# Will this change to a Trainium2 kernel pass its check?

The kernel runs 3 model parts in a row (beit, qwen317, starcoder3) on the 8 cores of one Trainium2 chip. It is written with Tile and Bass and kept as a source tree under src/, which a build step joins into one file. The check builds it, runs it in the instruction-level simulator with the race detector on, and compares the outputs with a reference. The source before the change passes.

## The change

~~~diff
--- a/src/common/mlp.py
+++ b/src/common/mlp.py
@@ -2,7 +2,7 @@
 from src.common.kit import ACT, BF
 CHUNKS, CHUNK = 3, 256
 SEMS = ("m_o", "m_u", "m_s", "m_h", "m_t", "m_e", "m_d", "m_ed", "m_ea", "p_sent")
-REMOTE = ("p_in0", "p_in1", "p_in2", "p_in3")
+REMOTE = ("p_in0", "p_in1", "p_in2", "p_in3", "p_last")
 ROWS = [("m_hid", (128, 2, 6, 128), BF), ("m_silu", (128, 2, CHUNK), BF)]
 FIRST_BANK = 2
 def order_dve(k, M, a):
@@ -67,6 +67,13 @@
             engine.activation(out, ps, ACT.Copy).then_inc(s["m_ea"], 1)
         else:
             engine.tensor_copy(out, ps).then_inc(s["m_ed"], 1)
+def down_pool_in_two(k, M, a):
+    nc, s, n, half = k.nc.gpsimd, k.sem, M.first + M.chunks * a, M.chunks // 2
+    for lo, hi, landed in ((0, half, f"p_in{M.half + a}"), (half, M.chunks, "p_last")):
+        nc.wait_ge(s["m_ed"], n // 2 + (hi + 1) // 2)
+        nc.wait_ge(s["m_ea"], n // 2 + hi // 2)
+        at = slice(lo * 512, hi * 512)
+        exchange.scatter(k, k.sb(M.recv)[:, a, at], k.sb(M.part)[:, a, at], "R (S q) c -> S (R q) c", landed, "p_sent")
 def down_pool(k, M, a):
     nc, s, n = k.nc.gpsimd, k.sem, M.first + M.chunks * (a + 1)
     nc.wait_ge(s["m_ed"], n // 2)
--- a/src/main.py
+++ b/src/main.py
@@ -73,9 +73,10 @@
             third.act(k)
             third.dve(k)
             third.pool(k)
+        with tc.If(rank == 0):
+            store(k, 0, [nc.sync])
         with tc.tile_critical(name="last", done={(end4, 1): k.memory(fourth.USED)}):
             fourth.run(k)
         with tc.If(rank == 0):
-            store(k, 0, [nc.sync, nc.scalar])
             store(k, 1, [nc.sync, nc.scalar])
 
--- a/src/qwen/config.py
+++ b/src/qwen/config.py
@@ -1,8 +1,5 @@
 T, D, DH, FF = 256, 2048, 128, 768
 TILES, FT, MT = T // 128, D // 128, FF // 128
-HALF = D // 2
 EPS = 1e-6
 SCALE = 0.088388348
-MASKED = -1e30
-COLS = 2
 
--- a/src/sections/fourth.py
+++ b/src/sections/fourth.py
@@ -2,7 +2,7 @@
 from src.star import mlp as s_mlp
 FIRST_USED = ("y2_sb1",)
 USED = ("spread", "s_recv", "s_res", "s_y2", *FIRST_USED)
-SENDS = {"a_sent": 5, "h_sent": 2, "d_sent": 5, "y_sent": 4, "p_sent": 6, "sent": 4}
+SENDS = {"a_sent": 5, "h_sent": 2, "d_sent": 5, "y_sent": 4, "p_sent": 7, "sent": 4}
 def run(k):
     s_mlp.sum_pe(k, 1)
     s_mlp.rows_dve(k, 1)
--- a/src/sections/third.py
+++ b/src/sections/third.py
@@ -23,7 +23,7 @@
     mlp.down_dve(k, S, 1)
 def pool(k):
     s_mlp.rows_pool(k, 0)
-    mlp.down_pool(k, S, 1)
+    mlp.down_pool_in_two(k, S, 1)
     k.nc.gpsimd.nop().then_inc(k.sem["end5"], 1)
 def sp(k):
     exchange.first_waits(k, k.nc.sync, {"y2_in0": 1})
--- a/src/star/mlp.py
+++ b/src/star/mlp.py
@@ -42,6 +42,8 @@
     nc.wait_ge(s[f"p_in{2 + a}"], exchange.LANDED)
     nc.wait_ge(*((s["z_y"], 1) if a else (s["f_rows"], 4)))
     for j in range(8):
+        if a and j == 4:
+            nc.wait_ge(s["p_last"], exchange.LANDED)
         sel = k.sb("spread")[:, 112 - 16 * j : 240 - 16 * j]
         mm = nc.matmul(k.bank(3)[:, 0:BLOCK], sel, recv[:, j * BLOCK : (j + 1) * BLOCK], start=j == 0, stop=j == 7)
     mm.then_inc(s["z_p"], 1)
--- a/src/star/norm.py
+++ b/src/star/norm.py
@@ -1,7 +1,7 @@
 from src.common import exchange, rows
 from src.common.consts import column
 from src.common.counts import ROOT_STAR, STAT_STAR
-from src.common.kit import ACT, ADD, FREE, MUL, SUB
+from src.common.kit import ACT, ADD, FREE, MAX, MUL, SUB
 from src.star.config import D, FT, WRAP
 SEMS = ("f_p", "f_d", "f_sq", "f_x", "f_rows")
 REMOTE = ("h3_in0", "h3_in1", "y1_in")
@@ -15,7 +15,7 @@
     nc, s, y1 = k.nc.vector, k.sem, k.sb("q_y1T")[:, a, 0:256]
     nc.wait_ge(s["f_p"], 3 * a + 1)
     nc.tensor_tensor(y1, k.bank(3)[:, 0:256], k.sb("q_x1T")[:, a, :], ADD).then_inc(s["f_d"], 1)
-    nc.wait_ge(s["f_d"], 8 * a + 1)
+    nc.wait_ge(s["f_d"], 9 * a + 1)
     tok = k.sb("r_tok")[:, a, :].rearrange("p (h s q) -> p s h q", h=2, q=16)
     halves = y1.rearrange("p (h n q) -> p h q n", h=2, q=16)
     nc.tensor_reduce(tok[:, 0, :, :], halves, axis=FREE, op=ADD)
@@ -23,7 +23,7 @@
     nc.tensor_reduce(tok[:, 1, :, :], k.sb("r_sq")[:, a, :].rearrange("p (h n q) -> p h q n", h=2, q=16), axis=FREE, op=ADD).then_inc(s["stat"], 1)
 def out_act(k, a):
     nc, s = k.nc.scalar, k.sem
-    nc.wait_ge(s["f_d"], 8 * a + 1)
+    nc.wait_ge(s["f_d"], 9 * a + 1)
     nc.activation(k.sb("r_sq")[:, a, :], k.sb("q_y1T")[:, a, 0:256], ACT.Square).then_inc(s["f_sq"], 1)
 def order_dve(k, a):
     nc, s, y1 = k.nc.vector, k.sem, k.sb("q_y1T")[:, a, :]
@@ -60,13 +60,15 @@
     mean, sq, var = (k.sb("s_mom")[:, a, n * 16 : (n + 1) * 16] for n in range(3))
     nc.wait_ge(s["f_p"], 3 * a + 2)
     nc.tensor_scalar(mean, ps[:, 256:272], 1.0 / D, 0.0, MUL, ADD).then_inc(s["f_d"], 1)
-    nc.wait_ge(s["f_d"], 8 * a + 2)
+    nc.wait_ge(s["f_d"], 9 * a + 2)
     nc.tensor_tensor(sq, mean, mean, MUL).then_inc(s["f_d"], 1)
-    nc.wait_ge(s["f_d"], 8 * a + 3)
+    nc.wait_ge(s["f_d"], 9 * a + 3)
     nc.scalar_tensor_tensor(var, ps[:, 272:288], 1.0 / D, sq, MUL, SUB).then_inc(s["f_d"], 1)
+    nc.wait_ge(s["f_d"], 9 * a + 4)
+    nc.tensor_scalar(var, var, 0.0, 0.0, MAX, ADD).then_inc(s["f_d"], 1)
 def root_act(k, a):
     nc, s = k.nc.scalar, k.sem
-    nc.wait_ge(s["f_d"], 8 * a + 4)
+    nc.wait_ge(s["f_d"], 9 * a + 5)
     nc.activation(k.sb("r_rs")[:, a, :], k.sb("s_mom")[:, a, 32:48], ACT.Sqrt, bias=k.sb("eps5")[:]).then_inc(s["root"], 1)
 def norm_dve(k, a):
     nc, s, rs, y1 = k.nc.vector, k.sem, k.sb("r_rs")[:, a, :], k.sb("q_y1T")[:, a, 0:256]
@@ -75,16 +77,16 @@
     nc.wait_ge(s["root"], ROOT_STAR + a + 1)
     nc.reciprocal(rs, rs).then_inc(s["flip"], 1)
     nc.wait_ge(s["flip"], ROOT_STAR + a + 1)
-    nc.wait_ge(s["f_d"], 8 * a + 5)
+    nc.wait_ge(s["f_d"], 9 * a + 6)
     nc.tensor_tensor(rows.tiles(t), rows.tiles(t), rows.each_tile(rs, WRAP), MUL).then_inc(s["f_d"], 1)
-    nc.wait_ge(s["f_d"], 8 * a + 6)
+    nc.wait_ge(s["f_d"], 9 * a + 7)
     for lo, hi in ((0, WRAP), (WRAP, FT)):
         gain = rows.each_token(column(k, "starcoder3_g_m", lo, hi - lo), hi - lo)
         op = nc.tensor_tensor(rows.tiles(g[:, lo * 16 : hi * 16]), rows.tiles(t[:, 0 : (hi - lo) * 16]), gain, MUL)
     op.then_inc(s["f_d"], 1)
-    nc.wait_ge(s["f_d"], 8 * a + 7)
+    nc.wait_ge(s["f_d"], 9 * a + 8)
     nc.tensor_tensor(rows.tiles(h), rows.tiles(g), rows.each_token(column(k, "starcoder3_b_m", 0, FT), FT), ADD).then_inc(s["f_d"], 1)
 def norm_pool(k, a):
-    k.nc.gpsimd.wait_ge(k.sem["f_d"], 8 * a + 8)
+    k.nc.gpsimd.wait_ge(k.sem["f_d"], 9 * a + 9)
     exchange.spread(k, k.sb("s_h_all")[:, a, :, :], k.sb("s_h")[:, a, :], "R p c -> S p R c", f"h3_in{a}", "sent")
 
~~~

## Review

The diff splits the second pool send in src/common/mlp.py into two scatters with a new semaphore p_last, and raises p_sent to 7 in src/sections/fourth.py. This look asks who increments, waits on or declares the p_in, p_last and p_sent semaphores, and where REMOTE and SENDS are consumed.

~~~text
$ grep -rnE 'p_in|p_last|p_sent|REMOTE|SENDS|LANDED' src
src/qwen/qkv.py:10:    nc.wait_ge(k.sem[f"y_in{a}"], exchange.LANDED)
src/qwen/qkv.py:31:    nc.wait_ge(s[f"ss_in{a}"], exchange.LANDED)
src/qwen/oproj.py:8:REMOTE = ("o_in0", "o_in1", "h2_in0", "h2_in1")
src/qwen/oproj.py:35:    exchange.scatter(k, k.sb("q_recv_o")[:, a, :], k.sb("q_part")[:, a, :], "R (S q) c -> S (R q) c", f"o_in{a}", "p_sent")
src/qwen/oproj.py:38:    nc.wait_ge(s[f"o_in{a}"], exchange.LANDED)
src/main.py:33:REMOTE = [*b_attn.REMOTE, *b_oproj.REMOTE, *b_mlp.REMOTE, *b_tail.REMOTE, *q_oproj.REMOTE, *mlp.REMOTE, *s_norm.REMOTE, *s_mlp.REMOTE]
src/main.py:50:        k.sem = sems.take(tc, LOCAL, REMOTE)
src/sections/fourth.py:5:SENDS = {"a_sent": 5, "h_sent": 2, "d_sent": 5, "y_sent": 4, "p_sent": 6, "sent": 4}
src/sections/fourth.py:11:    for name, n in SENDS.items():
src/common/mlp.py:4:SEMS = ("m_o", "m_u", "m_s", "m_h", "m_t", "m_e", "m_d", "m_ed", "m_ea", "p_sent")
src/common/mlp.py:5:REMOTE = ("p_in0", "p_in1", "p_in2", "p_in3")
src/common/mlp.py:10:    nc.wait_ge(s[f"{M.arrived}{a}"], exchange.LANDED)
src/common/mlp.py:12:        nc.wait_ge(s["p_sent"], M.sent)
src/common/mlp.py:62:        engine.wait_ge(s["p_sent"], M.sent)
src/common/mlp.py:74:    exchange.scatter(k, k.sb(M.recv)[:, a, :], k.sb(M.part)[:, a, :], "R (S q) c -> S (R q) c", f"p_in{M.half + a}", "p_sent")
src/common/exchange.py:3:LANDED, SENT = 16, 16
src/beit/tail.py:7:REMOTE = ("y_in0", "y_in1", "ss_in0", "ss_in1", "y0_in")
src/beit/mlp.py:8:REMOTE = ("d_in0", "d_in1", "d_in2")
src/beit/mlp.py:16:        nc.wait_ge(s[f"h_in{p}"], exchange.LANDED)
src/beit/attn.py:7:REMOTE = ("a_in",)
src/beit/oproj.py:10:REMOTE = ("h_in0", "h_in1")
src/beit/oproj.py:16:    nc.wait_ge(s["a_in"], exchange.LANDED * TILES)
src/star/norm.py:7:REMOTE = ("h3_in0", "h3_in1", "y1_in")
src/star/norm.py:11:    nc.wait_ge(s[f"p_in{a}"], exchange.LANDED)
src/star/mlp.py:7:REMOTE = ("y2_in0", "y2_in1")
src/star/mlp.py:42:    nc.wait_ge(s[f"p_in{2 + a}"], exchange.LANDED)
src/star/load.py:21:    windows = (("m_u", 4), ("p_in0", 16)), (("m_u", 5),), (("m_u", 6),)
~~~

The grep showed the waits on p_sent at src/common/mlp.py lines 12 and 62, the scatter on p_in at line 74, and the reader's wait at src/star/mlp.py line 42. From the hunk of src/common/mlp.py, this look asks what M.first, M.chunks, M.half and M.sent mean in down_pe, down_dve and down_pool, and which engines fill M.part in what order.

~~~text
$ cat -n src/common/mlp.py | sed -n '1,76p'
1	from src.common import exchange, stream
2	from src.common.kit import ACT, BF
3	CHUNKS, CHUNK = 3, 256
4	SEMS = ("m_o", "m_u", "m_s", "m_h", "m_t", "m_e", "m_d", "m_ed", "m_ea", "p_sent")
5	REMOTE = ("p_in0", "p_in1", "p_in2", "p_in3")
6	ROWS = [("m_hid", (128, 2, 6, 128), BF), ("m_silu", (128, 2, CHUNK), BF)]
7	FIRST_BANK = 2
8	def order_dve(k, M, a):
9	    nc, s = k.nc.vector, k.sem
10	    nc.wait_ge(s[f"{M.arrived}{a}"], exchange.LANDED)
11	    if M.half and a:
12	        nc.wait_ge(s["p_sent"], M.sent)
13	    for g in range(M.tiles // 4):
14	        out = k.sb(f"{M.input}{a}")[:, 4 * g : 4 * g + 4, :].rearrange("p j (r q) -> p r j q", q=16)
15	        src = k.sb(M.gathered)[:, a, :, 64 * g : 64 * g + 64].rearrange("p r (j q) -> p r j q", q=16)
16	        nc.tensor_copy(out, src).then_inc(s["m_o"], 1)
17	def ordered(k, M, a, j):
18	    if j % 4 == 0:
19	        k.nc.tensor.wait_ge(k.sem["m_o"], M.order + M.tiles // 4 * a + j // 4 + 1)
20	def turn_pe(k, M, u):
21	    nc, s, n, a = k.nc.tensor, k.sem, M.unit + u, u // CHUNKS
22	    nc.wait_ge(s["m_h"], n + 1)
23	    nc.wait_ge(s["m_e"], n)
24	    if u % CHUNKS == 0:
25	        nc.wait_ge(s["m_ed"], (M.first + M.chunks * a) // 2)
26	    for m in range(2):
27	        t = nc.transpose(k.bank_bf(4)[:, m * 128 : (m + 1) * 128], k.sb("m_tok")[:, n % 2, m * 128 : (m + 1) * 128], k.sb("ident")[:])
28	    t.then_inc(s["m_t"], 1)
29	def turn_dve(k, M, u):
30	    nc, s, n, a, c = k.nc.vector, k.sem, M.unit + u, u // CHUNKS, u % CHUNKS
31	    nc.wait_ge(s["m_t"], n + 1)
32	    if c == 0 and M.half:
33	        nc.wait_ge(s["m_d"], M.before * (a + 1))
34	    nc.tensor_copy(k.sb("m_hid")[:, a, 2 * c : 2 * c + 2, :], k.bank_bf(4)[:, 0:CHUNK].rearrange("p (m t) -> p m t", m=2)).then_inc(s["m_e"], 1)
35	def down_pe(k, M, a, last_turn):
36	    nc, s = k.nc.tensor, k.sem
37	    for c in range(M.chunks):
38	        n = M.first + M.chunks * a + c
39	        if c >= 4:
40	            nc.wait_ge(s["m_ea" if c % 2 else "m_ed"], (n - 4) // 2 + 1)
41	        elif c == 0 and n:
42	            nc.wait_ge(s["m_ed"], n // 2)
43	            nc.wait_ge(s["m_ea"], n // 2)
44	        for m in range(6):
45	            if c == 0 and a == 0:
46	                stream.landed(k, nc, M.down_load + m)
47	            if c == 0 and m == 0:
48	                nc.wait_ge(s["m_e"], M.unit + CHUNKS * a + 2)
49	            if c == 0 and m == 4:
50	                last_turn()
51	                nc.wait_ge(s["m_e"], M.unit + CHUNKS * (a + 1))
52	            bank = FIRST_BANK if c == 0 else 4 + c % 4
53	            mm = nc.matmul(k.bank(bank), k.sb("m_hid")[:, a, m, :], k.sb(M.down)[:, m, c * 512 : (c + 1) * 512], start=m == 0, stop=m == 5)
54	        mm.then_inc(s["m_d"], 1)
55	def down_dve(k, M, a):
56	    empty(k, k.nc.vector, M, a, 0)
57	def down_act(k, M, a):
58	    empty(k, k.nc.scalar, M, a, 1)
59	def empty(k, engine, M, a, odd):
60	    s = k.sem
61	    if M.sent:
62	        engine.wait_ge(s["p_sent"], M.sent)
63	    for c in range(odd, M.chunks, 2):
64	        engine.wait_ge(s["m_d"], M.first + M.chunks * a + c + 1)
65	        out, ps = k.sb(M.part)[:, a, c * 512 : (c + 1) * 512], k.bank(4 + c % 4 if c else FIRST_BANK)
66	        if odd:
67	            engine.activation(out, ps, ACT.Copy).then_inc(s["m_ea"], 1)
68	        else:
69	            engine.tensor_copy(out, ps).then_inc(s["m_ed"], 1)
70	def down_pool(k, M, a):
71	    nc, s, n = k.nc.gpsimd, k.sem, M.first + M.chunks * (a + 1)
72	    nc.wait_ge(s["m_ed"], n // 2)
73	    nc.wait_ge(s["m_ea"], n // 2)
74	    exchange.scatter(k, k.sb(M.recv)[:, a, :], k.sb(M.part)[:, a, :], "R (S q) c -> S (R q) c", f"p_in{M.half + a}", "p_sent")
~~~

The lines gave the formula for every count but not the values: n is M.first + M.chunks * a in the diff's down_pool_in_two and M.first + M.chunks * (a + 1) in down_pool, the even chunks go to the vector engine and the odd to scalar, and p_sent is awaited at M.sent. From the name S in src/sections/third.py and the hunk of src/star/mlp.py, what are the star values, and which part of recv does each product of the reader take?

~~~text
$ cat -n src/star/mlp.py | sed -n '1,80p'
1	from src.common import exchange, stream
2	from src.common.kit import ACT, ADD
3	from src.common.mlp import CHUNK, CHUNKS, ordered
4	from src.star import load
5	from src.star.config import FT
6	SEMS = ("z_b", "z_p", "z_y")
7	REMOTE = ("y2_in0", "y2_in1")
8	BLOCK = 384
9	class M:
10	    arrived, gathered, input, tiles, order = "h3_in", "s_h_all", "s_hx", FT, 8
11	    down, down_load, part, recv = "s_wdown", load.WDOWN, "s_part", "s_recv"
12	    unit, half, first, chunks, sent = 6, 2, 8, 6, 64
13	    before = 4
14	def up_pe(k, u, halfway=None):
15	    nc, s, a, c, n = k.nc.tensor, k.sem, u // CHUNKS, u % CHUNKS, M.unit + u
16	    if a == 0:
17	        stream.landed(k, nc, load.WUP + c)
18	        stream.landed(k, nc, load.LATE)
19	    if u == 0:
20	        stream.landed(k, nc, load.BUP)
21	    nc.wait_ge(s["m_h"], n - 1)
22	    ps = k.bank(n % 2)[:, 0:CHUNK]
23	    nc.matmul(ps, k.sb("ones")[0:1, :], k.sb("s_bup")[0:1, c * CHUNK : (c + 1) * CHUNK], start=True, stop=False)
24	    for j in range(FT):
25	        ordered(k, M, a, j)
26	        if halfway and j == FT // 2:
27	            halfway()
28	        mm = nc.matmul(ps, k.sb(f"s_hx{a}")[:, j, :], k.sb("s_wup")[:, j, c * CHUNK : (c + 1) * CHUNK], start=False, stop=j == FT - 1)
29	    mm.then_inc(s["m_u"], 1)
30	def up_act(k, u):
31	    nc, s, n = k.nc.scalar, k.sem, M.unit + u
32	    nc.wait_ge(s["m_u"], n + 1)
33	    nc.wait_ge(s["m_t"], n - 1)
34	    nc.activation(k.sb("m_tok")[:, n % 2, :], k.bank(n % 2)[:, 0:CHUNK], ACT.Gelu_apprx_tanh).then_inc(s["m_h"], 1)
35	def bias_pool(k, a):
36	    nc, s = k.nc.gpsimd, k.sem
37	    stream.landed(k, nc, load.BDOWN)
38	    nc.wait_ge(s["f_rows"], 2 * a + 2)
39	    nc.tensor_tensor(k.sb("s_res")[:, a, :], k.sb("s_xr")[:, a, :], k.sb("s_bd")[:], ADD).then_inc(s["z_b"], 1)
40	def sum_pe(k, a):
41	    nc, s, recv = k.nc.tensor, k.sem, k.sb("s_recv")[:, a, :]
42	    nc.wait_ge(s[f"p_in{2 + a}"], exchange.LANDED)
43	    nc.wait_ge(*((s["z_y"], 1) if a else (s["f_rows"], 4)))
44	    for j in range(8):
45	        sel = k.sb("spread")[:, 112 - 16 * j : 240 - 16 * j]
46	        mm = nc.matmul(k.bank(3)[:, 0:BLOCK], sel, recv[:, j * BLOCK : (j + 1) * BLOCK], start=j == 0, stop=j == 7)
47	    mm.then_inc(s["z_p"], 1)
48	def rows_dve(k, a):
49	    nc, s = k.nc.vector, k.sem
50	    nc.wait_ge(s["z_b"], a + 1)
51	    nc.wait_ge(s["z_p"], a + 1)
52	    nc.tensor_tensor(k.sb("s_y2")[:, a, :], k.bank(3)[:, 0:BLOCK], k.sb("s_res")[:, a, :], ADD).then_inc(s["z_y"], 1)
53	def rows_pool(k, a):
54	    k.nc.gpsimd.wait_ge(k.sem["z_y"], a + 1)
55	    exchange.to_first(k, [(lambda rank: k.sb(f"y2_sb{a}")[:, rank, :], k.sb("s_y2")[:, a, :])], f"y2_in{a}")
~~~

M has first 8, chunks 6, half 2 and sent 64, so for a=1 n is 8+6=14, the split falls at 3*512=1536, and blocks 0 to 3 end at 4*384=1536. From the scatter call with slice at in the diff, and LANDED in src/common/exchange.py: how are landed and p_sent raised, does a half width change the counts, and what does to_first issue on which queue?

~~~text
$ cat -n src/common/exchange.py | sed -n '1,60p'
1	from concourse.replica_groups import get_dma_mask_from_physical, logical_to_physical_core_id
2	from src.common.kit import CORES
3	LANDED, SENT = 16, 16
4	ENGINES = (16, 16, 16, 16, 8, 8, 8, 8)
5	FIRST = sum(ENGINES)
6	def spread(k, out, src, pattern, landed, sent, **sizes):
7	    k.nc.gpsimd.remote_dma_broadcast_einops(out, src, k.sem[landed], k.sem[sent], repeat=pattern, sizes=sizes or None)
8	def scatter(k, out, src, pattern, landed, sent, **sizes):
9	    k.nc.gpsimd.remote_dma_broadcast_einops(out, src, k.sem[landed], k.sem[sent], rearrange=pattern, sizes=sizes or None)
10	def to_first(k, sends, landed):
11	    for arm in k.nc.gpsimd.switch_core_id(n=128):
12	        rank = arm.logical % CORES
13	        first = logical_to_physical_core_id(arm.logical - rank, arm.node_id_4)
14	        engines = get_dma_mask_from_physical(arm.pa.phys, first)
15	        assert engines.bit_count() == ENGINES[rank], (arm, rank)
16	        for out, src in sends:
17	            k.nc.gpsimd.remote_dma(out(rank), src, k.sem[landed], k.sem["first_sent"], pid=first % CORES, routing_id=arm.pa.rid, dma_engine_mask=engines)
18	def first_waits(k, engine, landed, sent=0):
19	    for arm in engine.switch_core_id(n=128):
20	        rank = arm.logical % CORES
21	        if sent:
22	            engine.wait_ge(k.sem["first_sent"], sent * ENGINES[rank])
23	        if rank == 0:
24	            for name, count in landed.items():
25	                engine.wait_ge(k.sem[name], count * FIRST)
26	        elif not sent:
27	            engine.nop()
~~~

scatter passes landed and p_sent once per call, and these lines show no width-dependent count; the amount that the library adds is still to be seen. From the hunk of src/main.py: what does store read and wait on, on which queues, which critical section frees fourth.USED, and does moving store(k, 0) ahead of the last critical section leave its order sound?

~~~text
$ cat -n src/main.py | sed -n '24,82p'
24	    spec = {f"beit_w_{n}": (None, ALL) for n in ("q", "k", "v", "up")}
25	    spec |= {f"beit_b_{n}": (ALL,) for n in ("q", "k", "v", "up")}
26	    spec |= {"beit_pos_bias": (ALL, None), "beit_w_down": (ALL, None)}
27	    spec |= {f"qwen317_w_{n}": (None, ALL) for n in ("q", "k", "v", "gate", "up")}
28	    spec |= {f"qwen317_w_{n}": (ALL, None) for n in ("o", "down")}
29	    spec |= {"starcoder3_w_up": (None, ALL), "starcoder3_b_up": (ALL,), "starcoder3_w_down": (ALL, None)}
30	    return spec
31	LOCAL = [*stream.names(), *counts.SEMS, *consts.SEMS, *b_load.SEMS, *b_fold.SEMS, *b_ln1.SEMS, *b_attn.SEMS, *b_oproj.SEMS, *b_mlp.SEMS, *b_tail.SEMS,
32	         *q_load.SEMS, *q_qkv.SEMS, *q_attn.SEMS, *q_oproj.SEMS, *mlp.SEMS, *s_norm.SEMS, *s_mlp.SEMS]
33	REMOTE = [*b_attn.REMOTE, *b_oproj.REMOTE, *b_mlp.REMOTE, *b_tail.REMOTE, *q_oproj.REMOTE, *mlp.REMOTE, *s_norm.REMOTE, *s_mlp.REMOTE]
34	def store(k, a, queues):
35	    out = k.outs[2][a * 128 : (a + 1) * 128, :].rearrange("(r q) (j c) -> j q r c", q=16, j=8)
36	    for j in range(8):
37	        queues[j % len(queues)].dma_start(out=out[j], in_=k.sb(f"y2_sb{a}")[16 * j : 16 * j + 16, :, :])
38	def tile_stack_beit_qwen317_starcoder3_kernel(tc, ins, outs):
39	    nc = tc.nc
40	    base = -(-nc.sbuf_base // 32) * 32
41	    with nc.sbuf_tensor([128, arena.SIZE], mybir.dt.uint8) as slab:
42	        plan = arena.Arena(nc, slab, base, arena.psum_tensor(nc))
43	        rows, end = arena.stack(CONSTS, *consts.rows())
44	        assert end <= W1, end
45	        for part in (rows, b_plan.plan(), q_plan.plan(), s_plan.plan()):
46	            plan.place(part)
47	        k = Kit(tc, ins, outs, plan)
48	        k.y0_all = nc.dram_tensor("y0_all", [640, 1024], BF)
49	        k.y1_all = nc.dram_tensor("y1_all", [256, 2048], BF)
50	        k.sem = sems.take(tc, LOCAL, REMOTE)
51	        used = [n for n in plan.tensors if n not in (*second.FIRST_USED, *third.FIRST_USED, *fourth.FIRST_USED)]
52	        end1, end2, end3, end4, end5 = (k.sem[f"end{n}"] for n in (1, 2, 3, 4, 5))
53	        with tc.tile_critical(name="attention", done={(end1, 1): k.memory(used)}):
54	            first.sp(k)
55	            first.pe(k)
56	            first.act(k)
57	            first.dve(k)
58	            first.pool(k)
59	        rank = nc.partition_id([mybir.EngineType.SP, mybir.EngineType.Activation])
60	        with tc.tile_critical(name="hidden", done={(end2, 1): k.memory(second.USED), (end2, 2): [k.y0_all[:, :], k.y1_all[:, :]]}):
61	            second.sp(k)
62	            second.pe(k)
63	            second.act(k)
64	            second.dve(k)
65	            second.pool(k)
66	        with tc.If(rank == 0):
67	            nc.sync.dma_start(out=outs[0][:, :], in_=k.y0_all[:, :], max_dma_last_dim=1024)
68	            nc.sync.dma_start(out=outs[1][:, :], in_=k.y1_all[:, :], max_dma_last_dim=1024)
69	        early = [n for n in third.USED if n != "y2_sb0"]
70	        with tc.tile_critical(name="third", done={(end5, 1): k.memory(early), (end3, 1): [k.sb("y2_sb0")[:]]}):
71	            third.sp(k)
72	            third.pe(k)
73	            third.act(k)
74	            third.dve(k)
75	            third.pool(k)
76	        with tc.tile_critical(name="last", done={(end4, 1): k.memory(fourth.USED)}):
77	            fourth.run(k)
78	        with tc.If(rank == 0):
79	            store(k, 0, [nc.sync, nc.scalar])
80	            store(k, 1, [nc.sync, nc.scalar])
~~~

With the diff, store 0 stands in an If between the critical sections third and last and issues its DMAs on nc.sync, and third frees y2_sb0 on end3 and its other tiles on end5. From the hunk of src/sections/third.py: which instruction raises end3 and end5, and what stands ahead of the split sends on the pool engine?

~~~text
$ cat -n src/sections/third.py | sed -n '1,35p'
1	from src.common import exchange, mlp
2	from src.star import mlp as s_mlp
3	S = s_mlp.M
4	FIRST_USED = ("s_y2", "y2_sb0")
5	USED = ("spread", "ident", "ones", "m_hid", "m_tok", "s_hx1", "s_bup", "s_wup", "s_wdown", "s_part", "s_recv", "s_res", *FIRST_USED)
6	def pe(k):
7	    s_mlp.up_pe(k, 3)
8	    s_mlp.up_pe(k, 4)
9	    mlp.turn_pe(k, S, 3)
10	    s_mlp.sum_pe(k, 0)
11	    s_mlp.up_pe(k, 5)
12	    mlp.turn_pe(k, S, 4)
13	    mlp.down_pe(k, S, 1, lambda: mlp.turn_pe(k, S, 5))
14	def act(k):
15	    for u in (3, 4, 5):
16	        s_mlp.up_act(k, u)
17	    mlp.down_act(k, S, 1)
18	def dve(k):
19	    mlp.turn_dve(k, S, 3)
20	    s_mlp.rows_dve(k, 0)
21	    mlp.turn_dve(k, S, 4)
22	    mlp.turn_dve(k, S, 5)
23	    mlp.down_dve(k, S, 1)
24	def pool(k):
25	    s_mlp.rows_pool(k, 0)
26	    mlp.down_pool(k, S, 1)
27	    k.nc.gpsimd.nop().then_inc(k.sem["end5"], 1)
28	def sp(k):
29	    exchange.first_waits(k, k.nc.sync, {"y2_in0": 1})
30	    k.nc.sync.nop().then_inc(k.sem["end3"], 1)
~~~

The printed lines 78 to 80 of main.py hold both stores after section last. From the hunk of src/sections/fourth.py: which engines does fourth.run use, what does it wait for with SENDS, which tiles does it claim, and which instruction raises end4 there?

~~~text
$ cat -n src/sections/fourth.py | sed -n '1,30p'
1	from src.common import exchange
2	from src.star import mlp as s_mlp
3	FIRST_USED = ("y2_sb1",)
4	USED = ("spread", "s_recv", "s_res", "s_y2", *FIRST_USED)
5	SENDS = {"a_sent": 5, "h_sent": 2, "d_sent": 5, "y_sent": 4, "p_sent": 6, "sent": 4}
6	def run(k):
7	    s_mlp.sum_pe(k, 1)
8	    s_mlp.rows_dve(k, 1)
9	    s_mlp.rows_pool(k, 1)
10	    sp = k.nc.sync
11	    for name, n in SENDS.items():
12	        sp.wait_ge(k.sem[name], n * exchange.SENT)
13	    exchange.first_waits(k, sp, {"y2_in1": 1}, sent=9)
14	    sp.nop().then_inc(k.sem["end4"], 1)
~~~

These two reads showed that fourth waits p_sent at 7*16 after the change, that end3 comes from an SP nop and end5 from a pool nop, and that sends follow rows_pool. From the hunks of src/star/norm.py and src/qwen/config.py, which other lines use f_d, import HALF, MASKED, COLS or MAX, or limit the semaphores that take hands out?

~~~text
$ grep -rnE '"f_d"|\b(HALF|MASKED|COLS|MAX)\b|def take|clear|alloc_sem|semaphore|first_sent|import config|config import \*' src
src/qwen/config.py:3:HALF = D // 2
src/qwen/config.py:6:MASKED = -1e30
src/qwen/config.py:7:COLS = 2
src/qwen/attn.py:1:from src.common.kit import ACT, ADD, FREE, MAX, MUL
src/qwen/attn.py:56:    nc.tensor_reduce(mx, k.bank(3)[:, 0:512].rearrange("p (g r) -> p g r", g=2)[:, :, 0 : 128 * (a + 1)], axis=FREE, op=MAX, negate=True).then_inc(s["q_sd"], 1)
src/common/kit.py:5:POW, MAX = mybir.AluOpType.pow, mybir.AluOpType.max
src/common/counts.py:1:SEMS = ("root", "flip", "stat", "sent", "first_sent", "end1", "end2", "end3", "end4", "end5")
src/common/consts.py:12:MASKED = -1e30
src/common/consts.py:36:    for n, (name, step, base, op, fill) in enumerate((("ident", -1, 0, differ, 1.0), ("flip", 1, -127, differ, 1.0), ("mask", -1, 0, least, MASKED))):
src/common/exchange.py:17:            k.nc.gpsimd.remote_dma(out(rank), src, k.sem[landed], k.sem["first_sent"], pid=first % CORES, routing_id=arm.pa.rid, dma_engine_mask=engines)
src/common/exchange.py:22:            engine.wait_ge(k.sem["first_sent"], sent * ENGINES[rank])
src/common/sems.py:2:def take(tc, local, remote):
src/common/sems.py:3:    sems = {name: tc.alloc_semaphore(name) for name in local}
src/common/sems.py:4:    sems |= {name: tc.alloc_semaphore(name, fresh=True) for name in remote}
src/beit/attn.py:4:from src.common.kit import ACT, FREE, MAX
src/beit/attn.py:50:            nc.tensor_reduce(k.sb("b_nmax")[:, n : n + 1], banks(k, n)[:, 0:640], axis=FREE, op=MAX, negate=True).then_inc(s["a_max"], 1)
src/beit/oproj.py:11:HALF = FT // 2
src/beit/oproj.py:22:            if n == 0 and j % HALF == 0:
src/beit/oproj.py:23:                stream.landed(k, nc, load.WO + j // HALF)
src/beit/oproj.py:29:        t = nc.transpose(k.bank(6 + j // HALF)[:, j % HALF * OWN : (j % HALF + 1) * OWN], k.sb("b_x1")[:, j * 128 : (j + 1) * 128], k.sb("ident32")[0:OWN, 0:OWN])
src/beit/oproj.py:30:        if j % HALF == HALF - 1:
src/beit/oproj.py:44:        if ready and j % HALF == 0:
src/beit/oproj.py:45:            nc.wait_ge(*ready[j // HALF])
src/beit/oproj.py:46:        t = nc.transpose(banks[j // HALF][:, j % HALF * OWN : (j % HALF + 1) * OWN], src[:, j * 128 : (j + 1) * 128], ident[0:OWN, 0:OWN])
src/beit/oproj.py:47:        if j % HALF == HALF - 1:
src/beit/oproj.py:53:    nc.tensor_copy(k.sb("b_mixT")[:, 0:HALF, :], k.bank_bf(0)[:, 0 : HALF * OWN].rearrange("p (j t) -> p j t", t=OWN)).then_inc(s["o_d"], 1)
src/beit/oproj.py:71:    for j in range(HALF):
src/beit/oproj.py:75:        src = k.bank(6 + h)[:, 0 : HALF * OWN].rearrange("p (j a q) -> p a j q", j=HALF, q=16)
src/beit/oproj.py:76:        out = k.sb("b_xbT")[:, :, h * HALF : (h + 1) * HALF, :]
src/beit/oproj.py:78:            bias = k.sb("b_bdl")[:, h * HALF : (h + 1) * HALF].unsqueeze(2).to_broadcast([128, HALF, 16])
src/beit/oproj.py:83:    nc.activation(k.sb("b_mixT")[:, HALF:FT, :], k.bank_bf(1)[:, 0 : HALF * OWN].rearrange("p (j t) -> p j t", t=OWN), ACT.Copy).then_inc(s["o_a"], 1)
src/beit/oproj.py:89:    for j in range(HALF):
src/beit/oproj.py:90:        nc.activation(k.sb("b_h2T")[:, HALF + j, :], k.bank_bf(5)[:, j * OWN : (j + 1) * OWN], ACT.Identity,
src/beit/oproj.py:91:                      bias=column(k, "beit_b_m", HALF + j), scale=column(k, "beit_g_m", HALF + j)).then_inc(s["o_a"], 1)
src/beit/oproj.py:94:        on_act = p * PIECE // HALF
src/beit/oproj.py:95:        k.nc.gpsimd.wait_ge(k.sem["o_a" if on_act else "o_d"], (p + 1) * PIECE - HALF + 2 if on_act else 15 + (p + 1) * PIECE)
src/star/norm.py:6:SEMS = ("f_p", "f_d", "f_sq", "f_x", "f_rows")
src/star/norm.py:17:    nc.tensor_tensor(y1, k.bank(3)[:, 0:256], k.sb("q_x1T")[:, a, :], ADD).then_inc(s["f_d"], 1)
src/star/norm.py:18:    nc.wait_ge(s["f_d"], 8 * a + 1)
src/star/norm.py:26:    nc.wait_ge(s["f_d"], 8 * a + 1)
(54 lines in all)
~~~

The grep stopped at 40 of 54 lines; no import of HALF, MASKED or COLS from the qwen config appears, kit.py line 5 defines MAX, and remote semaphores come from tc.alloc_semaphore with fresh=True. From the hunks of src/star/norm.py: do the increments of f_d reach 9 per pass, in order, and which later waits still use 8?

~~~text
$ cat -n src/star/norm.py | sed -n '1,80p'
1	from src.common import exchange, rows
2	from src.common.consts import column
3	from src.common.counts import ROOT_STAR, STAT_STAR
4	from src.common.kit import ACT, ADD, FREE, MUL, SUB
5	from src.star.config import D, FT, WRAP
6	SEMS = ("f_p", "f_d", "f_sq", "f_x", "f_rows")
7	REMOTE = ("h3_in0", "h3_in1", "y1_in")
8	ROWS, RES = 256, 384
9	def sum_pe(k, a):
10	    nc, s = k.nc.tensor, k.sem
11	    nc.wait_ge(s[f"p_in{a}"], exchange.LANDED)
12	    nc.wait_ge(*((s["f_rows"], 2) if a else (s["root"], ROOT_STAR)))
13	    rows.add_up(k, k.bank(3), k.sb("q_recv")[:, a, :], WRAP).then_inc(s["f_p"], 1)
14	def out_dve(k, a):
15	    nc, s, y1 = k.nc.vector, k.sem, k.sb("q_y1T")[:, a, 0:256]
16	    nc.wait_ge(s["f_p"], 3 * a + 1)
17	    nc.tensor_tensor(y1, k.bank(3)[:, 0:256], k.sb("q_x1T")[:, a, :], ADD).then_inc(s["f_d"], 1)
18	    nc.wait_ge(s["f_d"], 8 * a + 1)
19	    tok = k.sb("r_tok")[:, a, :].rearrange("p (h s q) -> p s h q", h=2, q=16)
20	    halves = y1.rearrange("p (h n q) -> p h q n", h=2, q=16)
21	    nc.tensor_reduce(tok[:, 0, :, :], halves, axis=FREE, op=ADD)
22	    nc.wait_ge(s["f_sq"], a + 1)
23	    nc.tensor_reduce(tok[:, 1, :, :], k.sb("r_sq")[:, a, :].rearrange("p (h n q) -> p h q n", h=2, q=16), axis=FREE, op=ADD).then_inc(s["stat"], 1)
24	def out_act(k, a):
25	    nc, s = k.nc.scalar, k.sem
26	    nc.wait_ge(s["f_d"], 8 * a + 1)
27	    nc.activation(k.sb("r_sq")[:, a, :], k.sb("q_y1T")[:, a, 0:256], ACT.Square).then_inc(s["f_sq"], 1)
28	def order_dve(k, a):
29	    nc, s, y1 = k.nc.vector, k.sem, k.sb("q_y1T")[:, a, :]
30	    nc.tensor_copy(y1[:, 256:384], y1[:, 0:128]).then_inc(s["f_x"], 1)
31	    if a:
32	        nc.wait_ge(s["f_rows"], 2)
33	    nc.tensor_copy(k.sb("s_xa")[:].rearrange("p (t j q) -> p t j q", t=2, q=16), y1[:, 0:256].rearrange("p (j t q) -> p t j q", t=2, q=16))
34	    nc.wait_ge(s["f_x"], 2 * a + 1)
35	    nc.tensor_copy(k.sb("s_xb")[:].rearrange("p (t j q) -> p t j q", t=3, q=16), y1.rearrange("p (j t q) -> p t j q", t=3, q=16)).then_inc(s["f_x"], 1)
36	def rows_pe(k, a):
37	    nc, s, ps = k.nc.tensor, k.sem, k.bank_bf(3)
38	    nc.wait_ge(s["f_x"], 2 * a + 2)
39	    for n in range(5):
40	        src = k.sb("s_xa")[:, n * 128 : (n + 1) * 128] if n < 2 else k.sb("s_xb")[:, (n - 2) * 128 : (n - 1) * 128]
41	        t = nc.transpose(ps[:, n * 128 : (n + 1) * 128], src, k.sb("ident")[:])
42	    t.then_inc(s["f_p"], 1)
43	def total_pe(k, a):
44	    nc, s, tok = k.nc.tensor, k.sem, k.sb("r_tok")[:, a, :]
45	    nc.wait_ge(s["stat"], STAT_STAR + a + 1)
46	    nc.matmul(k.bank(3)[:, 256:288], k.sb("twos32")[:].to_broadcast([128, 128]), tok[:, 0:32], start=True, stop=False)
47	    nc.matmul(k.bank(3)[:, 256:288], k.sb("ones32")[:].to_broadcast([128, 128]), tok[:, 32:64], start=False, stop=True).then_inc(s["f_p"], 1)
48	def rows_act(k, a):
49	    nc, s = k.nc.scalar, k.sem
50	    nc.wait_ge(s["f_p"], 3 * a + 3)
51	    nc.activation(k.sb("q_y1")[:, a, :], k.bank_bf(3)[:, 0:ROWS], ACT.Copy).then_inc(s["f_rows"], 1)
52	    nc.activation(k.sb("s_xr")[:, a, :], k.bank_bf(3)[:, ROWS : ROWS + RES], ACT.Copy).then_inc(s["f_rows"], 1)
53	def rows_pool(k, a):
54	    k.nc.gpsimd.wait_ge(k.sem["f_rows"], 2 * a + 1)
55	    def place(rank):
56	        return k.y1_all[a * 128 + 16 * rank : a * 128 + 16 * rank + 16, :].rearrange("q (j c) -> j q c", j=8)
57	    exchange.to_first(k, [(place, k.sb("q_y1")[:, a, :])], "y1_in")
58	def moments_dve(k, a):
59	    nc, s, ps = k.nc.vector, k.sem, k.bank(3)
60	    mean, sq, var = (k.sb("s_mom")[:, a, n * 16 : (n + 1) * 16] for n in range(3))
61	    nc.wait_ge(s["f_p"], 3 * a + 2)
62	    nc.tensor_scalar(mean, ps[:, 256:272], 1.0 / D, 0.0, MUL, ADD).then_inc(s["f_d"], 1)
63	    nc.wait_ge(s["f_d"], 8 * a + 2)
64	    nc.tensor_tensor(sq, mean, mean, MUL).then_inc(s["f_d"], 1)
65	    nc.wait_ge(s["f_d"], 8 * a + 3)
66	    nc.scalar_tensor_tensor(var, ps[:, 272:288], 1.0 / D, sq, MUL, SUB).then_inc(s["f_d"], 1)
67	def root_act(k, a):
68	    nc, s = k.nc.scalar, k.sem
69	    nc.wait_ge(s["f_d"], 8 * a + 4)
70	    nc.activation(k.sb("r_rs")[:, a, :], k.sb("s_mom")[:, a, 32:48], ACT.Sqrt, bias=k.sb("eps5")[:]).then_inc(s["root"], 1)
71	def norm_dve(k, a):
72	    nc, s, rs, y1 = k.nc.vector, k.sem, k.sb("r_rs")[:, a, :], k.sb("q_y1T")[:, a, 0:256]
73	    t, g, h = k.sb("s_t")[:, a, :], k.sb("r_g")[:, a, :], k.sb("s_h")[:, a, :]
74	    nc.tensor_tensor(rows.tiles(t), rows.tiles(y1), rows.each_tile(k.sb("s_mom")[:, a, 0:16], WRAP), SUB).then_inc(s["f_d"], 1)
75	    nc.wait_ge(s["root"], ROOT_STAR + a + 1)
76	    nc.reciprocal(rs, rs).then_inc(s["flip"], 1)
77	    nc.wait_ge(s["flip"], ROOT_STAR + a + 1)
78	    nc.wait_ge(s["f_d"], 8 * a + 5)
79	    nc.tensor_tensor(rows.tiles(t), rows.tiles(t), rows.each_tile(rs, WRAP), MUL).then_inc(s["f_d"], 1)
80	    nc.wait_ge(s["f_d"], 8 * a + 6)
~~~

With the diff's hunks, f_d reaches nine per pass, all on the vector engine, and the waits in norm.py lines 14 to 80 are shifted to match. The grep of f_d was cut short, so it is still open whether a load window or another file waits on f_d, m_ed, m_ea or the pool's end semaphores with a count of the old numbering.

~~~text
$ grep -rnE 'f_d['"'"'"]|m_ed|m_ea"|p_sent|y2_sb0|"end[35]"|from src.qwen.config' src
src/qwen/mlp.py:5:from src.qwen.config import FT
src/qwen/attn.py:2:from src.qwen.config import DH, SCALE
src/qwen/qkv.py:5:from src.qwen.config import DH, FT
src/qwen/oproj.py:6:from src.qwen.config import D, FT
src/qwen/oproj.py:35:    exchange.scatter(k, k.sb("q_recv_o")[:, a, :], k.sb("q_part")[:, a, :], "R (S q) c -> S (R q) c", f"o_in{a}", "p_sent")
src/main.py:69:        early = [n for n in third.USED if n != "y2_sb0"]
src/main.py:70:        with tc.tile_critical(name="third", done={(end5, 1): k.memory(early), (end3, 1): [k.sb("y2_sb0")[:]]}):
src/sections/third.py:4:FIRST_USED = ("s_y2", "y2_sb0")
src/sections/third.py:27:    k.nc.gpsimd.nop().then_inc(k.sem["end5"], 1)
src/sections/third.py:30:    k.nc.sync.nop().then_inc(k.sem["end3"], 1)
src/sections/fourth.py:5:SENDS = {"a_sent": 5, "h_sent": 2, "d_sent": 5, "y_sent": 4, "p_sent": 6, "sent": 4}
src/sections/second.py:107:    for name, count in (("m_ed", 7), ("m_ea", 7), ("f_p", 6)):
src/common/mlp.py:4:SEMS = ("m_o", "m_u", "m_s", "m_h", "m_t", "m_e", "m_d", "m_ed", "m_ea", "p_sent")
src/common/mlp.py:12:        nc.wait_ge(s["p_sent"], M.sent)
src/common/mlp.py:25:        nc.wait_ge(s["m_ed"], (M.first + M.chunks * a) // 2)
src/common/mlp.py:40:            nc.wait_ge(s["m_ea" if c % 2 else "m_ed"], (n - 4) // 2 + 1)
src/common/mlp.py:42:            nc.wait_ge(s["m_ed"], n // 2)
src/common/mlp.py:43:            nc.wait_ge(s["m_ea"], n // 2)
src/common/mlp.py:62:        engine.wait_ge(s["p_sent"], M.sent)
src/common/mlp.py:67:            engine.activation(out, ps, ACT.Copy).then_inc(s["m_ea"], 1)
src/common/mlp.py:69:            engine.tensor_copy(out, ps).then_inc(s["m_ed"], 1)
src/common/mlp.py:72:    nc.wait_ge(s["m_ed"], n // 2)
src/common/mlp.py:73:    nc.wait_ge(s["m_ea"], n // 2)
src/common/mlp.py:74:    exchange.scatter(k, k.sb(M.recv)[:, a, :], k.sb(M.part)[:, a, :], "R (S q) c -> S (R q) c", f"p_in{M.half + a}", "p_sent")
src/common/counts.py:1:SEMS = ("root", "flip", "stat", "sent", "first_sent", "end1", "end2", "end3", "end4", "end5")
src/star/norm.py:6:SEMS = ("f_p", "f_d", "f_sq", "f_x", "f_rows")
src/star/norm.py:17:    nc.tensor_tensor(y1, k.bank(3)[:, 0:256], k.sb("q_x1T")[:, a, :], ADD).then_inc(s["f_d"], 1)
src/star/norm.py:18:    nc.wait_ge(s["f_d"], 8 * a + 1)
src/star/norm.py:26:    nc.wait_ge(s["f_d"], 8 * a + 1)
src/star/norm.py:62:    nc.tensor_scalar(mean, ps[:, 256:272], 1.0 / D, 0.0, MUL, ADD).then_inc(s["f_d"], 1)
src/star/norm.py:63:    nc.wait_ge(s["f_d"], 8 * a + 2)
src/star/norm.py:64:    nc.tensor_tensor(sq, mean, mean, MUL).then_inc(s["f_d"], 1)
src/star/norm.py:65:    nc.wait_ge(s["f_d"], 8 * a + 3)
src/star/norm.py:66:    nc.scalar_tensor_tensor(var, ps[:, 272:288], 1.0 / D, sq, MUL, SUB).then_inc(s["f_d"], 1)
src/star/norm.py:69:    nc.wait_ge(s["f_d"], 8 * a + 4)
src/star/norm.py:74:    nc.tensor_tensor(rows.tiles(t), rows.tiles(y1), rows.each_tile(k.sb("s_mom")[:, a, 0:16], WRAP), SUB).then_inc(s["f_d"], 1)
src/star/norm.py:78:    nc.wait_ge(s["f_d"], 8 * a + 5)
src/star/norm.py:79:    nc.tensor_tensor(rows.tiles(t), rows.tiles(t), rows.each_tile(rs, WRAP), MUL).then_inc(s["f_d"], 1)
src/star/norm.py:80:    nc.wait_ge(s["f_d"], 8 * a + 6)
src/star/norm.py:84:    op.then_inc(s["f_d"], 1)
(44 lines in all)
~~~

No f_d wait outside src/star/norm.py appears in the printed lines, src/sections/second.py line 107 names m_ed and m_ea at 7, and the listed imports from the qwen config take D, DH, FT and SCALE. From scatter and alloc_semaphore with fresh=True: where does the library define both, and If?

~~~text
$ grep -rnE 'def remote_dma_broadcast_einops|def alloc_semaphore|fresh|def If\b|class If\b|def remote_dma_broadcast\b|outstanding|in.flight' lib/concourse
(library or docs, not printed)
~~~

The grep pointed to lib/concourse/bass.py line 811 for remote_dma_broadcast_einops and to tile_rust.pyi lines 569 and 734 for If and alloc_semaphore. Does bass.py from line 811 allow the column slice of the diff, and does each send add a fixed amount?

~~~text
$ cat -n lib/concourse/bass.py | sed -n '811,885p'
(library or docs, not printed)
~~~

The bass.py lines did not answer the question: they pass the send on to the parent class, and state no column rule and no amount. Still open are the library's handling of the slice, the number of fresh semaphore ids, and the inside of If. The run is to show whether the source orders read so far are enough for the changed kernel to pass.

## Verdict

1. The change splits the second star send at column 1536, adds p_last, moves store 0 ahead of section last, and clamps the variance.
2. Send source: before, one scatter followed a wait on m_ed and one on m_ea, each at 10, for all six chunks. Now n=8+6*1=14; the first half waits m_ed 7+2=9 and m_ea 7+1=8, which are chunks 0, 2 and 1; the second waits 10 and 10. These match the parity loop in common/mlp.py lines 63-69.
3. Reader: blocks 0-3 of star/mlp.py end at 4*384=1536=3*512, so p_in3 covers them and p_last covers blocks 4-7.
4. Earlier arrival at a slower core: only local waits were dropped for the first half. The pool engine still runs rows_pool(0) first, whose z_y follows p_in2; down_pe has no remote wait between chunks 2 and 5.
5. p_sent: waits at 64=4*16 precede the two sends of the split; the last count becomes 7*16, matching the extra send.
6. f_d: nine increments per pass on the vector engine; the shifted waits match. The 54-line grep leaves 14 lines, all of norm.py.
7. Store 0: y2_sb0 is freed by end3, which SP raises after first_waits. SP in section last waits and then raises end4, so its delay likely blocks no sender.
8. Removed config names have no importer in the printed lines.
9. Weightiest risk: a wrong split count or column edge; items 2 and 3 close it. Open: library handling of column slices, fresh-id limits and If internals; likely sound, since the source already scatters slices [:, a, :], takes semaphores with fresh=True and opens an If on rank.

Forecast: passes.

## The check

~~~text
tile_stack_beit_qwen317_starcoder3.py: 37 modules, 1747 lines
Relative error of output 0 in the simulator: 3.366e-03
Relative error of output 1 in the simulator: 4.791e-03
Relative error of output 2 in the simulator: 5.373e-03
1 passed
~~~

## What the pass rests on

The run passed, with output 2 at 5.373e-03, so the orders read so far were enough, though a pass does not say which one holds. The split rests most on the p_last wait before block 4 in sum_pe of src/star/mlp.py. This run asks whether and how the kernel fails when that wait alone is taken away.

The p_last wait orders the tensor engine's reads of blocks 4 to 7 of s_recv[:, 1, :] after the arrival of the second send, which carries columns 1536 to 3071. The wait on p_in3 covers the first send alone. Without p_last, the tensor engine finishes its last chunk, finds p_in3 met or soon met, and reads those blocks, likely while the second send still waits for the vector and scalar engines to empty their chunks. The read should find bytes that the send has not yet written.

~~~diff
--- a/src/star/mlp.py
+++ b/src/star/mlp.py
@@ -42,8 +42,6 @@
     nc.wait_ge(s[f"p_in{2 + a}"], exchange.LANDED)
     nc.wait_ge(*((s["z_y"], 1) if a else (s["f_rows"], 4)))
     for j in range(8):
-        if a and j == 4:
-            nc.wait_ge(s["p_last"], exchange.LANDED)
         sel = k.sb("spread")[:, 112 - 16 * j : 240 - 16 * j]
         mm = nc.matmul(k.bank(3)[:, 0:BLOCK], sel, recv[:, j * BLOCK : (j + 1) * BLOCK], start=j == 0, stop=j == 7)
     mm.then_inc(s["z_p"], 1)
~~~

The build likely succeeds, and the run likely fails as a bad read: a tensor-engine matmul in sum_pe reads s_recv before the second send lands. A race detector report on the same bytes is the next likeliest outcome.

~~~text
tile_stack_beit_qwen317_starcoder3.py: 37 modules, 1745 lines
E   concourse.bass_interp.WorkerRaceCondition: Worker process crashed during simulation: 1 (exit code 1), 3 (exit code 1), 4 (exit code 1), 5 (exit code 1), 6 (exit code 1), 7 (exit code 1), 8 (exit code 1)
E   Worker 1 raised bass_rust.RaceCondition: Multi-core race on timed_kernel/s_recv_210: prior op issued by core 0, current op issued by core 0 (detected on core 0)
E   READ(timed_kernel/s_recv_210) without proper synchronization with prior op WRITE(timed_kernel/s_recv_210) that updates p_last to 2, but this READ only waited on p_last >= 0.
E   Prior Instruction I-4852 :  PL RemoteDMABroadcastHostgenTriggerAnt wait:S[m_ea]>=10 out=[dt.bfloat16@timed_kernel/s_recv_210_set+4608:[[6144, 128], [1, 1536]]] in=[dt.bfloat16@timed_kernel/s_part_217_set+4608:[[6144, 128], [1, 1536]]] contiguous_bytes=3072 remote_sem=225 remote_sem_name=p_last local_sem_update=SyncUpdate(sync_type='semaphore', id=197, ant_name='p_sent', update_mode='sem-add-imm', update_value=16, update_reg=None) src_stride_d=4194304 src_stride_i=262144 src_stride_j=0 dst_stride_s=4194304 dst_stride_i=262144 dst_stride_j=0 dim_i=16 dim_j=1 dst_shared=False cce=0 cce_dtype=0 replica_group_size=8 port_peer_only=False  layer=timed_kernel
E   Current Instruction I-4873 :  PE Matmult out=[dt.float32@psum_all_set+1536:[[4096, 128], [1, 384]]] in=[dt.bfloat16@timed_kernel/s_recv_210_set+4608:[[6144, 128], [1, 384]], dt.bfloat16@timed_kernel/spread_98_set+48:[[240, 128], [1, 128]]] start_tensor_calc=False stop_tensor_calc=False tile_size=(128, 128) tile_position=(0, 0)  layer=timed_kernel
E   Prior WRITE AP: PhysicalAccessPattern(ap=[[6144, 16], [1, 1536]], offset=4608, dtype=dt.bfloat16, dynamic_ap_info=None, memref='timed_kernel/s_recv_210', memsetref='timed_kernel/s_recv_210_set', shape_register=None, bass_ap=None)
E   Current READ AP: PhysicalAccessPattern(ap=[[6144, 128], [1, 384]], offset=4608, dtype=dt.bfloat16, dynamic_ap_info=None, memref='timed_kernel/s_recv_210', memsetref='timed_kernel/s_recv_210_set', shape_register=None, bass_ap=None)
E   Shadow view of prior WRITE:1845
E   Shadow view of current READ:1875
E   Prior Instruction Traceback:
E     File "test_sim_stack_beit_qwen317_starcoder3.py", line 1161, in test_tile_stack_beit_qwen317_starcoder3
E       _rtest()
E     File "test_sim_stack_beit_qwen317_starcoder3.py", line 867, in test_tile_stack_beit_qwen317_starcoder3
E       _ret = tile_stack_beit_qwen317_starcoder3_kernel(tc, ins, outs)
E     File "src/main.py:75, in tile_stack_beit_qwen317_starcoder3_kernel
E       sections_third__pool(k)
E     File "src/sections/third.py:26, in sections_third__pool
E       common_mlp__down_pool_in_two(k, sections_third__S, 1)
E     File "src/common/mlp.py:76, in common_mlp__down_pool_in_two
E       common_exchange__scatter(k, k.sb(M.recv)[:, a, at], k.sb(M.part)[:, a, at], "R (S q) c -> S (R q) c", landed, "p_sent")
E     File "src/common/exchange.py:9, in common_exchange__scatter
E       k.nc.gpsimd.remote_dma_broadcast_einops(out, src, k.sem[landed], k.sem[sent], rearrange=pattern, sizes=sizes or None)
E     File "concourse/bass.py", line 830, in remote_dma_broadcast_einops
E   Current Instruction Traceback:
E     File "test_sim_stack_beit_qwen317_starcoder3.py", line 1161, in test_tile_stack_beit_qwen317_starcoder3
E       _rtest()
E     File "test_sim_stack_beit_qwen317_starcoder3.py", line 867, in test_tile_stack_beit_qwen317_starcoder3
E       _ret = tile_stack_beit_qwen317_starcoder3_kernel(tc, ins, outs)
E     File "src/main.py:79, in tile_stack_beit_qwen317_starcoder3_kernel
E       sections_fourth__run(k)
E     File "src/sections/fourth.py:7, in sections_fourth__run
E       star_mlp__sum_pe(k, 1)
E     File "src/star/mlp.py:46, in star_mlp__sum_pe
E       mm = nc.matmul(k.bank(3)[:, 0:star_mlp__BLOCK], sel, recv[:, j * star_mlp__BLOCK : (j + 1) * star_mlp__BLOCK], start=j == 0, stop=j == 7)
E   caused by RuntimeError: in instruction I-4873: OpDebugInfo(OpDebugInfoData { op_name: None, tensorizer_id: None, filename: Some("tile_stack_beit_qwen317_starcoder3.py"), lineno: Some(1212), bass_funcname: Some("star_mlp__sum_pe"), kernel_name: Some("test_tile_stack_beit_qwen317_starcoder3:timed_kernel"), 
E   (The other workers' errors are in this exception's `raised`, and on stderr.)
1 failed
~~~

## Why

In src/common/mlp.py the second star send is split at column 1536: the first part raises p_in3, the second p_last. In src/star/mlp.py, sum_pe for a=1 waits for p_in3 before block 0 and for p_last before block 4, which starts at column 4*384=1536 of s_recv[:, 1, :]. With both waits the check passed; without the p_last wait it gave a RaceCondition on s_recv. The runs do not isolate the moved store, the variance clamp or the send counts.

The try slipped in expecting the read while the second send still waited for its chunks: the report names that send's write, with its wait m_ea>=10, as the prior operation.

The versions that passed waited in sum_pe for each send's semaphore before reading its columns of s_recv; the one lacking such a wait failed.

Read before the verdict: src/common/mlp.py:1-76, src/star/mlp.py:1-80, src/common/exchange.py:1-60, src/main.py:24-82, src/sections/third.py:1-35, src/sections/fourth.py:1-30, src/star/norm.py:1-80, lib/concourse/bass.py:811-885.
